# Will this change to a Trainium2 kernel pass its check?

The kernel runs 3 model parts in a row (electra, cnx2, lstm) on the 8 cores of one Trainium2 chip. It is written with Tile and Bass and kept as a source tree under src/, which a build step joins into one file. The check builds it, runs it in the instruction-level simulator with the race detector on, and compares the outputs with a reference. The source before the change passes.

## The change

~~~diff
--- a/src/cnx2/ffn.py
+++ b/src/cnx2/ffn.py
@@ -8,10 +8,10 @@
 def up(env, s, b):
     nc, a, pe, act, dve, pool = env.nc, env.arena, s.pe, s.act, s.dve, s.pool
     s.need(nc.tensor, f"c_wup{b}")
-    for k in range(KT):
+    for k in range(KT if b == 0 else 0):
         heat(env, s.take((k // 2, k % 2)), 1)
     ps = [s.take(bank)[:, PAD:PAD + POS] for bank in UP]
-    heat(env, a.banks[3][:, 0, :], 4)
+    heat(env, a.banks[3][:, 0, :], 0 if b == 0 else 3)
     hall = [a[f"c_hall{h}"][:].rearrange("p r (k t) -> p r k t", k=HK) for h in range(2)]
     def part(m, h):
         for i in range(HK):
--- a/src/common/heat.py
+++ b/src/common/heat.py
@@ -1,5 +1,5 @@
 def heat(env, bank, n):
-    nc, a = env.nc, env.arena
+    nc, a, mm = env.nc, env.arena, None
     for _ in range(n):
         mm = nc.tensor.matmul(bank, lhsT=a["ones"][:], rhs=a["heat"][:], start=True, stop=True)
     return mm
--- a/src/electra/rows.py
+++ b/src/electra/rows.py
@@ -7,7 +7,7 @@
 from src.electra.config import D, EPS, HEADS, KEEP
 Act = mybir.ActivationFunctionType
 HALF = D // 2
-def between(env, s):
+def between(env, s, loads):
     nc, a, vec, x1, pool = env.nc, env.arena, env.arena["e_vec"], env.arena["e_x1"], s.pool
     columns.turn(env, s, "e_stage", 16, (0, 1), "col_a")
     edge_masks(env, s)
@@ -15,6 +15,7 @@
     s.note("e_x1", (pool, pool(nc.gpsimd.tensor_tensor(out=x1[:], in0=a["e_res"][:], in1=vec[:, 0, :], op=Op.add))))
     pool(nc.gpsimd.tensor_tensor(out=a["e_bias"][:], in0=vec[:, 2, :], in1=vec[:, 3, :], op=Op.add))
     s.done(pool, pool.n, "e_res", "e_bias")
+    env.stream.issue_pool(s, loads)
     prepare.cols(env, s, 0, (0, 1))
     prepare.diagonals(env, s, 0, 0, 3)
 def normalize(env, s, parts, residual):
--- a/src/lstm/layer.py
+++ b/src/lstm/layer.py
@@ -1,12 +1,13 @@
+from src.common.heat import heat
 from src.lstm import prepare, rows
-from src.lstm.config import GROUP, STEPS
+from src.lstm.config import GROUP, SLOTS, STEPS
 from src.lstm.post import Post
 from src.lstm.recur import Recurrence
 PLAN = {
-    4: ["0.project"], 5: ["0.share_x", "0.stats"], 6: ["0.turn"], 8: ["1.project"], 9: ["1.share_x", "1.stats"], 10: ["1.turn"], 11: ["0.up"],
+    4: ["0.project"], 5: ["0.share_x", "0.stats"], 6: ["0.turn"], 7: ["0.up"], 8: ["0.down", "1.project"], 9: ["0.share_parts", "1.share_x", "1.stats"],
+    10: ["0.total", "1.turn"], 11: ["0.share_out", "1.up"],
 }
-TAIL = ["2.project", "0.down", "2.share_x", "0.share_parts", "1.up", "2.stats", "2.turn", "1.down", "1.share_parts", "2.up", "0.total", "2.down", "2.share_parts",
-        "0.share_out", "1.total", "1.share_out", "2.total", "2.share_out"]
+TAIL = ["2.project", "2.share_x", "1.down", "1.share_parts", "2.stats", "2.turn", "2.up", "1.total", "2.down", "2.share_parts", "1.share_out", "2.total", "2.share_out"]
 SENDS = ("share_x", "share_parts", "share_out")
 def run(env, s):
     posts, rec = [Post(env, s, g) for g in range(3)], Recurrence(env, s)
@@ -43,8 +44,12 @@
     rec.cell(i)
     if i + 1 < STEPS:
         rec.bias(i + 1)
-        rec.gates_x(i + 1)
+        rec.gates_x(i + 1, range(0, 8))
     rec.share(i)
+    if i + 1 < STEPS:
+        rec.gates_x(i + 1, range(8, SLOTS))
+    if i < 4 or i in (5, 9):
+        heat(env, s.take((3, 0)), 4)
     for name in names:
         if name.split(".")[1] not in SENDS:
             stage(posts, name)
@@ -52,8 +57,8 @@
         rows.turn(env, s, i)
     if i in (1, 2, 7):
         posts[{1: 0, 2: 1, 7: 2}[i]].residual()
-    if i == 3:
+    if i == 1:
         prepare.mlp_bias(env, s)
-    if i in (3, 5, 7):
-        prepare.mlp_gain(env, s, range(2 * (i - 3), 2 * (i - 1)))
+    if i in (2, 3, 4, 5, 6, 7):
+        prepare.mlp_gain(env, s, range(2 * (i - 2), 2 * (i - 1)))
 
--- a/src/lstm/loads.py
+++ b/src/lstm/loads.py
@@ -12,8 +12,8 @@
 def w_in(env):
     src = env.ins["lstm_w_in"].rearrange("(k p) (g u) -> p k g u", p=128, g=4)[:, :, :, bass.ds(env.pid["sp"] * UNITS, UNITS)]
     return [Load("l_win", env.arena["l_win"][:, 6 * h:6 * h + 6, g, :], src[:, 6 * h:6 * h + 6, g, :]) for g in range(4) for h in range(2)]
-def w_back(env):
-    src = env.ins["lstm_w_back"].rearrange("(r s q) (g u) -> s g r q u", r=8, s=SLOTS, q=16, g=4)[:, :, :, :, bass.ds(env.pid["sp"] * UNITS, UNITS)]
+def w_back(env, queue="sp"):
+    src = env.ins["lstm_w_back"].rearrange("(r s q) (g u) -> s g r q u", r=8, s=SLOTS, q=16, g=4)[:, :, :, :, bass.ds(env.pid[queue] * UNITS, UNITS)]
     return [Load("l_wback", env.arena["l_wback"][:, s, g, :], src[s, g]) for s in range(SLOTS) for g in range(4)]
 def mlp_small(env):
     a, ins = env.arena, env.ins
--- a/src/lstm/recur.py
+++ b/src/lstm/recur.py
@@ -13,23 +13,23 @@
         return self.env.arena.banks[0][:, i % 2, 0:G]
     def gates(self, i, lhs, w, slots, start=False, stop=False):
         ps = self.bank(i)
-        for c in range(slots):
+        for c in slots:
             for j in range(CT):
                 mm = self.env.nc.tensor.matmul(ps[BATCH * j:BATCH * j + BATCH, :].rearrange("p (g v) -> p g v", g=4), lhsT=lhs(c),
-                                               rhs=w(c)[:, :, V * j:V * j + V], start=start and c == 0, stop=stop and c == slots - 1)
+                                               rhs=w(c)[:, :, V * j:V * j + V], start=start and c == 0, stop=stop and c == SLOTS - 1)
         return mm
     def bias(self, i):
         a = self.env.arena
         self.s.take((0, i % 2))
-        return self.gates(i, lambda c: a["part"][:], lambda c: a["l_bin"][:], 1, start=True)
-    def gates_x(self, i, stop=False):
+        return self.gates(i, lambda c: a["part"][:], lambda c: a["l_bin"][:], [0], start=True)
+    def gates_x(self, i, slots=range(SLOTS), stop=False):
         a = self.env.arena
-        return self.gates(i, lambda c: a["y1t"][:, c % 6, BATCH * i:BATCH * i + BATCH], lambda c: a["l_win"][:, c, :, :], SLOTS, stop=stop)
+        return self.gates(i, lambda c: a["y1t"][:, c % 6, BATCH * i:BATCH * i + BATCH], lambda c: a["l_win"][:, c, :, :], slots, stop=stop)
     def gates_h(self, i, stop=True):
         a, nc = self.env.arena, self.env.nc
         if i in self.arrived:
             self.mails[(i - 1) % 2].arrived.hold(nc.tensor, self.arrived[i])
-        mm = self.gates(i, lambda c: a["l_hT"][:, i, BATCH * c:BATCH * c + BATCH], lambda c: a["l_wback"][:, weight_slot(c), :, :], SLOTS, stop=stop)
+        mm = self.gates(i, lambda c: a["l_hT"][:, i, BATCH * c:BATCH * c + BATCH], lambda c: a["l_wback"][:, weight_slot(c), :, :], range(SLOTS), stop=stop)
         self.ready = self.s.pe(mm) if stop else None
     def cell(self, i):
         env, s, nc, a = self.env, self.s, self.env.nc, self.env.arena
--- a/src/schedule.py
+++ b/src/schedule.py
@@ -28,8 +28,8 @@
     issue(s, eloads.second(env) + mixed(wide[0:5], thin[0:10]))
     qkv.run(env, s)
     attend.run(env, s)
-    rows.between(env, s)
-    issue(s, eloads.third(env) + cloads.weights(env, 0) + mixed(cloads.weights(env, 1), thin[10:16]) + mixed(wide[5:], thin[16:]) + lloads.initial(env),
+    rows.between(env, s, lloads.w_back(env, "pool")[10:28])
+    issue(s, eloads.third(env) + cloads.weights(env, 0) + mixed(cloads.weights(env, 1), thin[28:34]) + mixed(wide[5:], thin[34:]) + lloads.initial(env),
           gate=s.board["e_mixR"][0])
     marks = rows.mix_out(env, s)
     hid = ffn.up(env, s, marks)
~~~

## Review

The diff moves part of the w_back loads onto a Pool queue, reorders LSTM post stages, cuts heating matmuls in src/cnx2/ffn.py and adds some in src/lstm/layer.py. What does src/schedule.py issue, in which order, and what do thin and wide hold?

~~~text
$ cat -n src/schedule.py | sed -n '1,70p'
1	from src.cnx2 import layer as cnx2
2	from src.cnx2 import loads as cloads
3	from src.cnx2 import prepare as cprep
4	from src.common import columns, constants, exchange
5	from src.common.lines import section
6	from src.common.map import place
7	from src.electra import attend, ffn, leave, qkv, rows
8	from src.electra import loads as eloads
9	from src.lstm import layer as lstm
10	from src.lstm import loads as lloads
11	from src.lstm import prepare
12	from src.lstm import rows as lrows
13	def mixed(wide, thin):
14	    n, out = -(-len(thin) // len(wide)), []
15	    for i, load in enumerate(wide):
16	        out += [load, *thin[n * i:n * i + n]]
17	    return out
18	def electra(env, s):
19	    issue = env.stream.issue
20	    x, small = eloads.first(env)
21	    issue(s, x)
22	    issue(s, small, queue=env.nc.scalar)
23	    constants.build(env, s, 3072)
24	    exchange.hello(env, s)
25	    env.read_core_index()
26	    env.stream.issue_pool(s, eloads.rows(env), columns.loads(env, "e_stage", eloads.vectors(env)), cloads.small(env, 0), cloads.small(env, 1), lloads.state(env))
27	    wide, thin = lloads.w_in(env), lloads.w_back(env)
28	    issue(s, eloads.second(env) + mixed(wide[0:5], thin[0:10]))
29	    qkv.run(env, s)
30	    attend.run(env, s)
31	    rows.between(env, s)
32	    issue(s, eloads.third(env) + cloads.weights(env, 0) + mixed(cloads.weights(env, 1), thin[10:16]) + mixed(wide[5:], thin[16:]) + lloads.initial(env),
33	          gate=s.board["e_mixR"][0])
34	    marks = rows.mix_out(env, s)
35	    hid = ffn.up(env, s, marks)
36	    cprep.cols(env, s, 1, (2, 0))
37	    prepare.initial(env, s, (2, 1))
38	    cprep.diagonals(env, s, 0, 3, 7)
39	    leave.turn(env, s, ffn.down(env, s, hid))
40	    return lloads.mlp_small(env) + lloads.mlp(env)
41	def run(env):
42	    place(env.arena)
43	    constants.identity(env)
44	    with section(env, "main") as s:
45	        left = electra(env, s)
46	        cnx2.run(env, s, left)
47	        posts = lstm.run(env, s)
48	        banks = [b[:] for b in env.arena.banks]
49	        for line in (s.pe, s.act, s.dve):
50	            s.done(line, line.n, *banks)
51	    leave.store(env)
52	    lrows.store(env)
53	    for p in posts:
54	        p.store()
~~~

schedule.py line 27 shows wide as w_in and thin as w_back; the change places entries 10 to 27 of w_back on the pool path after rows.between starts. Where are issue_pool and Load defined, and which lines name issue_pool?

~~~text
$ grep -rnE 'issue_pool|class |def issue|stream|\.pid|l_wback|l_win' src
src/electra/rows.py:14:    env.stream.hold(nc.gpsimd, "e_res", "e_vec")
src/electra/rows.py:37:    env.stream.hold(nc.tensor, "e_wo")
src/electra/ffn.py:32:    env.stream.hold(nc.tensor, "e_brow", "e_wup")
src/electra/ffn.py:54:    env.stream.hold(nc.tensor, "e_wdown")
src/electra/loads.py:2:from src.common.stream import Load
src/electra/loads.py:19:    a, ins, pid = env.arena, env.ins, env.pid["sp"]
src/electra/qkv.py:9:    pe, act, dve, hold = s.pe, s.act, s.dve, env.stream.hold
src/cnx2/layer.py:11:        env.stream.issue(s, [loads.pop(0) for _ in range(min(n, len(loads)))], gate=(mail.arrived, mail.arrived.n))
src/cnx2/ffn.py:47:    env.stream.hold(nc.tensor, f"c_wdown{b}")
src/cnx2/prepare.py:20:    env.stream.hold(nc.tensor, f"c_wup{b}")
src/cnx2/loads.py:2:from src.common.stream import Load
src/schedule.py:19:    issue = env.stream.issue
src/schedule.py:26:    env.stream.issue_pool(s, eloads.rows(env), columns.loads(env, "e_stage", eloads.vectors(env)), cloads.small(env, 0), cloads.small(env, 1), lloads.state(env))
src/common/arena.py:10:class Arena:
src/common/lines.py:2:class Line:
src/common/lines.py:11:class Section:
src/common/stream.py:3:class Load:
src/common/stream.py:6:class Stream:
src/common/stream.py:10:    def issue(self, s, loads, queue=None, gate=None):
src/common/stream.py:20:    def issue_pool(self, s, *groups):
src/common/constants.py:28:    m = s.pool(env.nc.gpsimd.tensor_copy(out=env.arena["edge"][:], in_=env.arena["edges"][:, bass.ds(env.pid["pool"], 2)]))
src/common/columns.py:2:from src.common.stream import Load
src/common/columns.py:13:    env.stream.hold(nc.tensor, stage)
src/common/env.py:3:from src.common.stream import Stream
src/common/env.py:4:class Env:
src/common/env.py:11:        self.stream = Stream(self)
src/common/env.py:13:        self.pid = {}
src/common/env.py:15:        self.pid = {"sp": self.nc.sync.partition_id(), "pool": self.nc.gpsimd.partition_id()}
src/common/exchange.py:3:class Mail:
src/lstm/recur.py:8:class Recurrence:
src/lstm/recur.py:27:        return self.gates(i, lambda c: a["y1t"][:, c % 6, BATCH * i:BATCH * i + BATCH], lambda c: a["l_win"][:, c, :, :], SLOTS, stop=stop)
src/lstm/recur.py:32:        mm = self.gates(i, lambda c: a["l_hT"][:, i, BATCH * c:BATCH * c + BATCH], lambda c: a["l_wback"][:, weight_slot(c), :, :], SLOTS, stop=stop)
src/lstm/recur.py:64:        s.done(s.pe, s.pe.n, "l_hT", "l_wback", "l_win", "y1t", "l_bin", "part", "l_h")
src/lstm/layer.py:28:        env.stream.hold(nc.tensor, "l_bin", "l_win", "l_wback")
src/lstm/plan.py:3:RECUR = [("l_win", (128, SLOTS, 4, UNITS), BF16), ("l_wback", (128, SLOTS, 4, UNITS), BF16)]
src/lstm/prepare.py:6:    env.stream.hold(nc.gpsimd, "l_h0")
src/lstm/prepare.py:18:    env.stream.hold(nc.vector, "l_c0")
src/lstm/prepare.py:26:    env.stream.hold(nc.tensor, "l_wmup")
src/lstm/post.py:8:class Post:
src/lstm/post.py:28:        src = a["l_y1r"][:, g, bass.ds(self.env.pid["pool"] % 4 * UNITS, UNITS)]
(53 lines in all)
~~~

The grep named src/common/stream.py lines 3 to 20 for Load, Stream, issue and issue_pool, and holds of l_wback in src/lstm/layer.py line 28. Which semaphore and which count does issue_pool use, and does hold wait for both pool and sync queues?

~~~text
$ cat -n src/common/stream.py | sed -n '1,60p'
1	RING = 12
2	LOADED = 16
3	class Load:
4	    def __init__(self, name, dst, src):
5	        self.name, self.dst, self.src = name, dst, src
6	class Stream:
7	    def __init__(self, env):
8	        self.env, self.at, self.own, self.here = env, 0, 0, {}
9	        self.ring = [env.tc.alloc_semaphore(f"load{i}") for i in range(RING)]
10	    def issue(self, s, loads, queue=None, gate=None):
11	        eng = queue or self.env.nc.sync
12	        if gate and loads:
13	            gate[0].hold(eng, gate[1])
14	        for load in loads:
15	            slot, turn = self.at % RING, self.at // RING
16	            self.at += 1
17	            if turn:
18	                eng.wait_ge(self.ring[slot], LOADED * turn)
19	            self.start(s, eng, load, self.ring[slot], LOADED * (turn + 1))
20	    def issue_pool(self, s, *groups):
21	        for group in groups:
22	            self.own += 1
23	            sem = self.env.tc.alloc_semaphore(f"pload{self.own}")
24	            for load in group:
25	                self.start(s, self.env.nc.gpsimd, load, sem, LOADED * len(group))
26	    def start(self, s, eng, load, sem, count):
27	        eng.dma_start(out=load.dst, in_=load.src).then_inc(sem, LOADED)
28	        self.here.setdefault(load.name, {})[sem.num] = (sem, count)
29	        s.done_at.setdefault((sem, count), []).append(self.env.arena[load.name][:])
30	    def hold(self, engine, *names, first=None):
31	        for name in names:
32	            for sem, count in [*self.here[name].values()][:first]:
33	                engine.wait_ge(sem, count)
~~~

stream.py line 23 gives each pool group its own semaphore and lines 30 to 33 make hold wait for both queues. The grep also named Line and Section in src/common/lines.py. How do lines and sections number their marks, and what do need, done and take wait on?

~~~text
$ cat -n src/common/lines.py | sed -n '1,80p'
1	from contextlib import contextmanager
2	class Line:
3	    def __init__(self, tc, name, step=1, fresh=False):
4	        self.sem, self.step, self.n, self.name = tc.alloc_semaphore(name, fresh=fresh), step, 0, name
5	    def __call__(self, inst):
6	        inst.then_inc(self.sem, self.step)
7	        self.n += self.step
8	        return self.n
9	    def hold(self, engine, mark):
10	        engine.wait_ge(self.sem, mark)
11	class Section:
12	    def __init__(self, env, done):
13	        self.env, self.done_at, self.board, self.credit = env, done, {}, {}
14	        self.pe, self.act, self.dve, self.pool = env.lines
15	    def done(self, line, mark, *names):
16	        whole = [self.env.arena[n][:] if isinstance(n, str) else self.env.arena.pair_of(n) for n in names]
17	        self.done_at.setdefault((line.sem, mark), []).extend(whole)
18	    def close_lines(self):
19	        for line in (*self.env.lines, *self.env.transfers):
20	            if line.n:
21	                self.done_at.setdefault((line.sem, line.n), [])
22	    def note(self, name, *marks):
23	        self.board[name] = marks
24	    def need(self, engine, *names):
25	        for name in names:
26	            for line, mark in self.board[name]:
27	                line.hold(engine, mark)
28	    def meet(self, *engines):
29	        for engine in engines:
30	            for line in self.env.lines:
31	                line.hold(engine, line.n)
32	    def give(self, bank, line, mark):
33	        self.credit[bank] = (line, mark)
34	    def take(self, bank):
35	        if bank in self.credit:
36	            line, mark = self.credit.pop(bank)
37	            line.hold(self.env.nc.tensor, mark)
38	        return self.env.arena.banks[bank[0]][:, bank[1], :]
39	@contextmanager
40	def section(env, name):
41	    done = {}
42	    with env.tc.tile_critical(name=name, done=done):
43	        sec = Section(env, done)
44	        yield sec
45	        sec.close_lines()
~~~

Hazards open: w_back bytes shared with live tiles without the e_mixR gate, LSTM stage order. schedule.py line 6 imports place from src.common.map, and w_back's destination decides the first hazard. Where does place put l_wback, and which tiles precede it there?

~~~text
$ cat -n src/common/map.py | sed -n '1,80p'
1	from src.cnx2 import plan as cnx2
2	from src.common import constants
3	from src.electra import plan as electra
4	from src.lstm import plan as lstm
5	def place(a):
6	    small = a.stack(0, constants.PLAN + cnx2.CONSTS + cnx2.SHARED + lstm.CONSTS)
7	    weights = a.stack(small, electra.WEIGHTS)
8	    assert a.stack(small, lstm.MLP + lstm.POST_ROWS) <= weights
9	    kept = a.stack(weights, electra.KEPT + cnx2.MAIL + cnx2.KEPT)
10	    state = a.stack(kept, lstm.STATE)
11	    bridge = a.stack(state, electra.CONSTS + electra.BRIDGE)
12	    work = max(a.stack(bridge, electra.FRONT), a.stack(bridge, electra.BACK), a.stack(state, cnx2.WORK))
13	    cweights = a.stack(work, cnx2.WEIGHTS)
14	    assert a.stack(work, lstm.POST) <= cweights
15	    end = a.stack(cweights, lstm.RECUR)
16	    print("arena:", a.base, small, weights, kept, state, bridge, work, cweights, end)
~~~

The map puts RECUR last, from cweights to end, so the w_back bytes lie beyond the other stacks of place. The diff reorders PLAN and TAIL and the step body. What does src/lstm/layer.py run at each step, and which order do the stages and steps keep before the change?

~~~text
$ cat -n src/lstm/layer.py | sed -n '1,60p'
1	from src.lstm import prepare, rows
2	from src.lstm.config import GROUP, STEPS
3	from src.lstm.post import Post
4	from src.lstm.recur import Recurrence
5	PLAN = {
6	    4: ["0.project"], 5: ["0.share_x", "0.stats"], 6: ["0.turn"], 8: ["1.project"], 9: ["1.share_x", "1.stats"], 10: ["1.turn"], 11: ["0.up"],
7	}
8	TAIL = ["2.project", "0.down", "2.share_x", "0.share_parts", "1.up", "2.stats", "2.turn", "1.down", "1.share_parts", "2.up", "0.total", "2.down", "2.share_parts",
9	        "0.share_out", "1.total", "1.share_out", "2.total", "2.share_out"]
10	SENDS = ("share_x", "share_parts", "share_out")
11	def run(env, s):
12	    posts, rec = [Post(env, s, g) for g in range(3)], Recurrence(env, s)
13	    rows.gather(env, s)
14	    for i in range(STEPS):
15	        step(env, s, rec, posts, i)
16	    rec.close()
17	    rec.mails[(STEPS - 1) % 2].arrived.hold(env.nc.vector, rec.arrived[STEPS])
18	    posts[2].keep(STEPS - 1)
19	    for name in TAIL:
20	        stage(posts, name)
21	    return posts
22	def stage(posts, name):
23	    g, what = name.split(".")
24	    getattr(posts[int(g)], what)()
25	def step(env, s, rec, posts, i):
26	    nc, names = env.nc, PLAN.get(i, [])
27	    if i == 0:
28	        env.stream.hold(nc.tensor, "l_bin", "l_win", "l_wback")
29	        s.need(nc.tensor, "part", "l_start")
30	        rec.bias(0)
31	        rec.gates_h(0, stop=False)
32	        s.need(nc.tensor, "y1t_first")
33	        rec.ready = s.pe(rec.gates_x(0, stop=True))
34	        s.need(nc.tensor, "y1t")
35	    else:
36	        rec.gates_h(i)
37	        for e in (nc.vector, nc.gpsimd):
38	            rec.mails[(i - 1) % 2].arrived.hold(e, rec.arrived[i])
39	        posts[(i - 1) // GROUP].keep(i - 1)
40	    for name in names:
41	        if name.split(".")[1] in SENDS:
42	            stage(posts, name)
43	    rec.cell(i)
44	    if i + 1 < STEPS:
45	        rec.bias(i + 1)
46	        rec.gates_x(i + 1)
47	    rec.share(i)
48	    for name in names:
49	        if name.split(".")[1] not in SENDS:
50	            stage(posts, name)
51	    if i in (0, 1, 2):
52	        rows.turn(env, s, i)
53	    if i in (1, 2, 7):
54	        posts[{1: 0, 2: 1, 7: 2}[i]].residual()
55	    if i == 3:
56	        prepare.mlp_bias(env, s)
57	    if i in (3, 5, 7):
58	        prepare.mlp_gain(env, s, range(2 * (i - 3), 2 * (i - 1)))
~~~

The stages named in PLAN belong to Post, defined at src/lstm/post.py line 8. Which tiles, banks and exchanges does each stage use, and which board marks does it wait on?

~~~text
$ cat -n src/lstm/post.py | sed -n '1,80p'
1	from concourse import bass, mybir
2	from concourse.alu_op_type import AluOpType as Op
3	from src.common import norm
4	from src.common.arena import BF16
5	from src.common.exchange import Mail
6	from src.lstm.config import BATCH, EPS, H, ROWS, SLOTS, UNITS, weight_slot
7	Act = mybir.ActivationFunctionType
8	class Post:
9	    def __init__(self, env, s, g):
10	        self.env, self.s, self.g, self.a, self.nc = env, s, g, env.arena, env.nc
11	        self.x_mail, self.p_mail, self.o_mail = (Mail(env, f"l_{n}{g}") for n in ("x", "p", "o"))
12	    def note(self, key, line, m):
13	        self.s.note(f"{key}{self.g}", (line, m))
14	    def need(self, engine, *keys):
15	        self.s.need(engine, *(f"{key}{self.g}" for key in keys))
16	    def sent_before(self, key, engine):
17	        if self.g:
18	            self.s.need(engine, f"{key}{self.g - 1}")
19	    def keep(self, step):
20	        a, i = self.a, step % 4
21	        if i == 0 and self.g:
22	            self.s.need(self.nc.vector, f"l_tr_read{self.g - 1}")
23	        src = a["l_hT"][:, step + 1, :].rearrange("p (c b) -> p c b", b=BATCH)
24	        self.note("kept", self.s.dve, self.s.dve(self.nc.vector.tensor_copy(out=a["l_tr"][:, :, BATCH * i:BATCH * i + BATCH], in_=src)))
25	        self.s.done(self.s.dve, self.s.dve.n, "l_tr", "l_hT")
26	    def residual(self):
27	        a, g = self.a, self.g
28	        src = a["l_y1r"][:, g, bass.ds(self.env.pid["pool"] % 4 * UNITS, UNITS)]
29	        self.s.need(self.nc.gpsimd, f"l_y1r{g}")
30	        self.env.stream.hold(self.nc.gpsimd, "l_bo")
31	        if g == 2:
32	            self.s.need(self.nc.gpsimd, "x_sent0")
33	        self.note("xres", self.s.pool, self.s.pool(self.nc.gpsimd.tensor_tensor(out=a["l_xres"][:, g % 2, :], in0=src, in1=a["l_bo"][:], op=Op.add)))
34	        self.s.done(self.s.pool, self.s.pool.n, "l_y1r", "l_bo", "l_xres")
35	    def project(self):
36	        a, nc, s, g = self.a, self.nc, self.s, self.g
37	        ps, xo = s.take((2, 0))[:, 0:UNITS], a["l_xo"][:, g, :]
38	        self.need(nc.tensor, "kept")
39	        self.env.stream.hold(nc.tensor, "l_wo")
40	        for c in range(SLOTS):
41	            mm = nc.tensor.matmul(ps, lhsT=a["l_tr"][:, c, :], rhs=a["l_wo"][:, weight_slot(c), :], start=c == 0, stop=c == SLOTS - 1)
42	        m = s.pe(mm)
43	        s.pe.hold(nc.vector, m)
44	        self.note("l_tr_read", s.pe, m)
45	        self.need(nc.vector, "xres")
46	        x = s.dve(nc.vector.tensor_tensor(out=xo, in0=ps, in1=a["l_xres"][:, g % 2, :], op=Op.add))
47	        s.give((2, 0), s.dve, x)
48	        s.dve.hold(nc.gpsimd, x)
49	        self.sent_before("x_sent", nc.gpsimd)
50	        self.env.stream.hold(nc.gpsimd, "l_bmd")
51	        c = s.pool(nc.gpsimd.tensor_copy(out=a["l_xs"][:], in_=xo))
52	        self.note("xs", s.pool, c)
53	        s.pool.hold(nc.gpsimd, c)
54	        self.note("xo", s.pool, s.pool(nc.gpsimd.tensor_tensor(out=xo, in0=xo, in1=a["l_bmd"][:], op=Op.add)))
55	        s.done(s.pe, m, "l_tr", "l_wo")
56	        s.done(s.dve, x, "l_xres", "l_xo")
57	        s.done(s.pool, s.pool.n, "l_xo", "l_xs", "l_bmd")
58	    def share_x(self):
59	        self.need(self.nc.gpsimd, "xs")
60	        m = self.x_mail.send(self.env, self.a["l_xall"][:, self.g % 2, :, :], self.a["l_xs"][:], "repeat", "R p f -> S p R f")
61	        self.note("xall", self.x_mail.arrived, m)
62	        self.s.done(self.x_mail.arrived, m, "l_xall")
63	        self.note("x_sent", self.x_mail.sent, self.x_mail.sent.n)
64	        self.s.done(self.x_mail.sent, self.x_mail.sent.n, "l_xs")
65	    def stats(self):
66	        a, nc, s = self.a, self.nc, self.s
67	        x, mv = a["l_xall"][:, self.g % 2, :, :].rearrange("p r f -> p (r f)"), a["l_mv"][:, self.g % 2, :]
68	        self.need(nc.vector, "xall")
69	        for i in range(3):
70	            norm.row_chunk_stats(self.env, s, a["l_stats"][:], i, x[:, 512 * i:512 * i + 512])
71	        m = norm.row_scale(self.env, s, a["l_stats"][:], 3, mv, EPS, root="pool")
72	        self.note("scale", s.pool, m)
73	        s.done(s.dve, s.dve.n, "l_xall", "l_stats", "l_mv")
74	        s.done(s.pool, m, "l_mv", "half")
75	    def turn(self):
76	        a, nc, s = self.a, self.nc, self.s
77	        x, mv = a["l_xall"][:, self.g % 2, :, :].rearrange("p r f -> p (r f)"), a["l_mv"][:, self.g % 2, :]
78	        self.need(nc.vector, "scale")
79	        for h in range(2):
80	            m = norm.row_normal(self.env, s, a["l_nx"][:, 768 * h:768 * h + 768], x[:, 768 * h:768 * h + 768], mv)
~~~

The change splits gates_x around share in the step body. What do cell, share and the other methods of Recurrence in src/lstm/recur.py write, and on which waits?

~~~text
$ cat -n src/lstm/recur.py | sed -n '1,75p'
1	from concourse import mybir
2	from concourse.alu_op_type import AluOpType as Op
3	from src.common.arena import BF16
4	from src.common.exchange import Mail
5	from src.lstm.config import BATCH, CT, SLOTS, V, weight_slot
6	Act = mybir.ActivationFunctionType
7	G = 4 * V
8	class Recurrence:
9	    def __init__(self, env, s):
10	        self.env, self.s, self.mails = env, s, [Mail(env, f"l_h{i}") for i in range(2)]
11	        self.arrived, self.updated = {}, {}
12	    def bank(self, i):
13	        return self.env.arena.banks[0][:, i % 2, 0:G]
14	    def gates(self, i, lhs, w, slots, start=False, stop=False):
15	        ps = self.bank(i)
16	        for c in range(slots):
17	            for j in range(CT):
18	                mm = self.env.nc.tensor.matmul(ps[BATCH * j:BATCH * j + BATCH, :].rearrange("p (g v) -> p g v", g=4), lhsT=lhs(c),
19	                                               rhs=w(c)[:, :, V * j:V * j + V], start=start and c == 0, stop=stop and c == slots - 1)
20	        return mm
21	    def bias(self, i):
22	        a = self.env.arena
23	        self.s.take((0, i % 2))
24	        return self.gates(i, lambda c: a["part"][:], lambda c: a["l_bin"][:], 1, start=True)
25	    def gates_x(self, i, stop=False):
26	        a = self.env.arena
27	        return self.gates(i, lambda c: a["y1t"][:, c % 6, BATCH * i:BATCH * i + BATCH], lambda c: a["l_win"][:, c, :, :], SLOTS, stop=stop)
28	    def gates_h(self, i, stop=True):
29	        a, nc = self.env.arena, self.env.nc
30	        if i in self.arrived:
31	            self.mails[(i - 1) % 2].arrived.hold(nc.tensor, self.arrived[i])
32	        mm = self.gates(i, lambda c: a["l_hT"][:, i, BATCH * c:BATCH * c + BATCH], lambda c: a["l_wback"][:, weight_slot(c), :, :], SLOTS, stop=stop)
33	        self.ready = self.s.pe(mm) if stop else None
34	    def cell(self, i):
35	        env, s, nc, a = self.env, self.s, self.env.nc, self.env.arena
36	        ps, gc, m2 = self.bank(i), a["l_gc"], a["l_m"]
37	        iff, o = a["l_if"][:, i % 2, :], a["l_o"][:, i % 2, :]
38	        s.pe.hold(nc.scalar, self.ready)
39	        s.act(nc.scalar.activation(gc[:, 0:V], ps[:, 2 * V:3 * V], Act.Tanh))
40	        m = s.act(nc.scalar.activation(iff, ps[:, 0:2 * V], Act.Sigmoid))
41	        s.act.hold(nc.vector, m)
42	        p = s.dve(nc.vector.tensor_tensor(out=m2[:], in0=iff, in1=gc[:], op=Op.mult))
43	        s.give((0, i % 2), s.act, s.act(nc.scalar.activation(o, ps[:, 3 * V:4 * V], Act.Sigmoid)))
44	        s.dve.hold(nc.vector, p)
45	        u = s.dve(nc.vector.tensor_tensor(out=gc[:, V:2 * V], in0=m2[:, 0:V], in1=m2[:, V:2 * V], op=Op.add))
46	        s.dve.hold(nc.scalar, u)
47	        t = s.act(nc.scalar.activation(a["l_tc"][:], gc[:, V:2 * V], Act.Tanh))
48	        s.act.hold(nc.vector, t)
49	        self.updated[i] = s.dve(nc.vector.tensor_tensor(out=a["l_h"][:], in0=o, in1=a["l_tc"][:], op=Op.mult))
50	    def share(self, i):
51	        env, s, nc, a = self.env, self.s, self.env.nc, self.env.arena
52	        pt, hs, mail = s.take((1, i % 2))[0:V, :].bitcast(BF16)[:, 0:128], a["l_hs"][:, i % 2, :], self.mails[i % 2]
53	        s.dve.hold(nc.tensor, self.updated[i])
54	        m = s.pe(nc.tensor.transpose(pt, a["l_h"][:], a["ident"][:]))
55	        s.pe.hold(nc.vector, m)
56	        mail.sent.hold(nc.vector, mail.sent.n)
57	        m = s.dve(nc.vector.tensor_copy(out=hs, in_=pt))
58	        s.give((1, i % 2), s.dve, m)
59	        s.dve.hold(nc.gpsimd, m)
60	        dst = a["l_hT"][:, i + 1, :].rearrange("p (k f) -> p k f", k=3)
61	        self.arrived[i + 1] = mail.send(env, dst, hs, "repeat", "R (k q) f -> S (R q) k f", k=3, q=16)
62	    def close(self):
63	        s = self.s
64	        s.done(s.pe, s.pe.n, "l_hT", "l_wback", "l_win", "y1t", "l_bin", "part", "l_h")
65	        s.done(s.act, s.act.n, "l_if", "l_o", "l_gc", "l_tc")
66	        s.done(s.dve, s.dve.n, "l_if", "l_o", "l_gc", "l_m", "l_tc", "l_h", "l_hs")
67	        for mail in self.mails:
68	            mail.close(s, ["l_hT"], ["l_hs"])
~~~

The change moves mlp_bias to step 1 and mlp_gain to steps 2 to 7. Which tiles and banks do these functions in src/lstm/prepare.py use, and which loads do they hold for?

~~~text
$ cat -n src/lstm/prepare.py | sed -n '1,60p'
1	from src.common import columns, fold
2	from src.common.arena import BF16
3	from src.lstm.config import BATCH, SLOTS, V, weight_slot
4	def initial(env, s, bank):
5	    nc, a = env.nc, env.arena
6	    env.stream.hold(nc.gpsimd, "l_h0")
7	    h0 = a["l_h0p"][:].rearrange("b (s c) -> b s c", s=SLOTS)
8	    m = s.pool(nc.gpsimd.tensor_copy(out=h0.rearrange("b s (r q) -> b s r q", r=8), in_=a["l_h0"][:].rearrange("b (r s q) -> b s r q", r=8, q=16)))
9	    s.done(s.pool, m, "l_h0", "l_h0p")
10	    ps = s.take(bank).bitcast(BF16)
11	    s.pool.hold(nc.tensor, m)
12	    for c in range(SLOTS):
13	        mm = nc.tensor.transpose(ps[:, BATCH * c:BATCH * c + BATCH], h0[:, weight_slot(c), :], a["ident"][0:BATCH, 0:BATCH])
14	    m = s.pe(mm)
15	    s.pe.hold(nc.vector, m)
16	    m2 = s.dve(nc.vector.tensor_copy(out=a["l_hT"][:, 0, :], in_=ps[:, 0:SLOTS * BATCH]))
17	    s.give(bank, s.dve, m2)
18	    env.stream.hold(nc.vector, "l_c0")
19	    last = s.dve(nc.vector.tensor_copy(out=a["l_gc"][:, V:2 * V], in_=a["l_c0"][:]))
20	    s.note("l_start", (s.dve, last))
21	    s.done(s.pe, m, "l_h0p")
22	    s.done(s.dve, last, "l_c0")
23	def mlp_bias(env, s):
24	    nc, a, col = env.nc, env.arena, env.arena["l_col"]
25	    columns.turn(env, s, "l_stage", 27, (3, 1), "l_col", "l_colb")
26	    env.stream.hold(nc.tensor, "l_wmup")
27	    s.need(nc.tensor, "l_colb")
28	    m = fold.bias(env, s, a["l_wmup"], SLOTS, 3, a["l_colb"][:, 12:24], col[:, 24:27], a["l_bmup"][:], (3, 1))
29	    s.note("l_bmup", (s.dve, m))
30	    s.done(s.pe, s.pe.n, "l_colb")
31	    s.dve.hold(nc.gpsimd, m)
32	def mlp_gain(env, s, ks):
33	    m = fold.gain(env, s, env.arena["l_wmup"], env.arena["l_col"], ks, s.pool)
34	    s.note("l_wmup", (s.pool, m))
35	    s.done(s.pool, m, "l_wmup", "l_col")
~~~

In layer.py the stages run at line 50 before mlp_gain at line 58, and 0.up moves to step 7, where slots 10 and 11 are scaled. What does up wait on, and which l_wmup slots does it read?

~~~text
$ cat -n src/lstm/post.py | sed -n '75,154p'
75	    def turn(self):
76	        a, nc, s = self.a, self.nc, self.s
77	        x, mv = a["l_xall"][:, self.g % 2, :, :].rearrange("p r f -> p (r f)"), a["l_mv"][:, self.g % 2, :]
78	        self.need(nc.vector, "scale")
79	        for h in range(2):
80	            m = norm.row_normal(self.env, s, a["l_nx"][:, 768 * h:768 * h + 768], x[:, 768 * h:768 * h + 768], mv)
81	            s.dve.hold(nc.tensor, m)
82	            ps = s.take((2, h)).bitcast(BF16)
83	            for c in range(6):
84	                mm = nc.tensor.transpose(ps[:, 128 * c:128 * c + 128], a["l_nx"][:, 768 * h + 128 * c:768 * h + 128 * c + 128], a["ident"][:])
85	            m = s.pe(mm)
86	            out, src = a["l_nT"][:, self.g % 2, 6 * h:6 * h + 6, :], ps[:, 0:768].rearrange("p (c r) -> p c r", c=6)
87	            if h == 0:
88	                s.pe.hold(nc.scalar, m)
89	                self.note("nT0_", s.act, s.act(nc.scalar.activation(out, src, Act.Copy)))
90	                s.give((2, 0), s.act, s.act.n)
91	            else:
92	                s.pe.hold(nc.vector, m)
93	                self.note("nT1_", s.dve, s.dve(nc.vector.tensor_copy(out=out, in_=src)))
94	                s.give((2, 1), s.dve, s.dve.n)
95	        s.done(s.pe, s.pe.n, "l_nx", "ident")
96	        s.done(s.act, s.act.n, "l_nT")
97	        s.done(s.dve, s.dve.n, "l_nT", "l_nx", "l_mv", "l_xall")
98	    def up(self, ms=range(3)):
99	        a, nc, s = self.a, self.nc, self.s
100	        self.need(nc.tensor, "nT0_", "nT1_")
101	        s.need(nc.tensor, "l_wmup")
102	        s.need(nc.scalar, "l_bmup")
103	        for m in ms:
104	            ps = s.take((3, 0))[:, ROWS * m:ROWS * m + ROWS]
105	            for k in range(SLOTS):
106	                mm = nc.tensor.matmul(ps, lhsT=a["l_wmup"][:, k, 128 * m:128 * m + 128], rhs=a["l_nT"][:, self.g % 2, k, :], start=k == 0, stop=k == SLOTS - 1)
107	            s.pe.hold(nc.scalar, s.pe(mm))
108	            self.note("hid", s.act, s.act(nc.scalar.activation(a["l_hid"][:, m, :], ps, Act.Relu, bias=a["l_bmup"][:, m:m + 1])))
109	            s.give((3, 0), s.act, s.act.n)
110	        s.done(s.pe, s.pe.n, "l_nT", "l_wmup")
111	        s.done(s.act, s.act.n, "l_hid", "l_bmup")
112	    def down(self, ns=range(3)):
113	        a, nc, s = self.a, self.nc, self.s
114	        self.need(nc.tensor, "hid")
115	        self.env.stream.hold(nc.tensor, "l_wmdown")
116	        for e in (nc.scalar, nc.vector):
117	            self.sent_before("p_sent", e)
118	        for n in ns:
119	            bank = ((3, 1), (2, 0), (2, 1))[n]
120	            ps = s.take(bank)
121	            for m in range(3):
122	                mm = nc.tensor.matmul(ps, lhsT=a["l_hid"][:, m, :], rhs=a["l_wmdown"][:, m, 512 * n:512 * n + 512], start=m == 0, stop=m == 2)
123	            m = s.pe(mm)
124	            out = a["l_psend"][:, 512 * n:512 * n + 512]
125	            if n == 1:
126	                s.pe.hold(nc.scalar, m)
127	                self.note(f"part{n}_", s.act, s.act(nc.scalar.activation(out, ps, Act.Copy)))
128	                s.give(bank, s.act, s.act.n)
129	            else:
130	                s.pe.hold(nc.vector, m)
131	                self.note(f"part{n}_", s.dve, s.dve(nc.vector.tensor_copy(out=out, in_=ps)))
132	                s.give(bank, s.dve, s.dve.n)
133	        s.done(s.pe, s.pe.n, "l_hid", "l_wmdown")
134	        s.done(s.act, s.act.n, "l_psend")
135	        s.done(s.dve, s.dve.n, "l_psend")
136	    def share_parts(self):
137	        for n in range(3):
138	            self.need(self.nc.gpsimd, f"part{n}_")
139	        m = self.p_mail.send(self.env, self.a["l_precv"][:, self.g, :, :], self.a["l_psend"][:], "rearrange", "R p (S f) -> S p R f")
140	        self.note("precv", self.p_mail.arrived, m)
141	        self.s.done(self.p_mail.arrived, m, "l_precv")
142	        self.note("p_sent", self.p_mail.sent, self.p_mail.sent.n)
143	        self.s.done(self.p_mail.sent, self.p_mail.sent.n, "l_psend")
144	    def total(self):
145	        a, nc, s, g = self.a, self.nc, self.s, self.g
146	        ps = s.take((3, 0))[:, 0:UNITS]
147	        self.need(nc.tensor, "precv")
148	        for r in range(8):
149	            mm = nc.tensor.matmul(ps, lhsT=a["ident"][:], rhs=a["l_precv"][:, g, r, :], start=r == 0, stop=r == 7)
150	        m = s.pe(mm)
151	        s.pe.hold(nc.vector, m)
152	        self.need(nc.vector, "xo")
153	        self.sent_before("o_sent", nc.vector)
154	        self.note("own", s.dve, s.dve(nc.vector.tensor_tensor(out=a["l_own"][:], in0=ps, in1=a["l_xo"][:, g, :], op=Op.add)))
~~~

prepare.py lines 28 and 33 delegate to fold.bias and fold.gain, and mlp_gain scales l_wmup over ks on the pool line. Does fold.gain write l_wmup in place, and which waits does it and fold.bias set?

~~~text
$ cat -n src/common/fold.py | sed -n '1,16p'
1	from concourse.alu_op_type import AluOpType as Op
2	def bias(env, s, w, kt, mt, col, b_up, out, bank):
3	    nc, ps = env.nc, s.take(bank)
4	    for m in range(mt):
5	        for k in range(kt):
6	            mm = nc.tensor.matmul(ps[:, m:m + 1], lhsT=w[:, k, 128 * m:128 * m + 128], rhs=col[:, k:k + 1], start=k == 0, stop=k == kt - 1)
7	    m = s.pe(mm)
8	    s.pe.hold(nc.vector, m)
9	    m = s.dve(nc.vector.tensor_tensor(out=out, in0=ps[:, 0:mt], in1=b_up, op=Op.add))
10	    s.give(bank, s.dve, m)
11	    return m
12	def gain(env, s, w, col, ks, line):
13	    eng = env.nc.gpsimd if line is s.pool else env.nc.vector
14	    for k in ks:
15	        m = line(eng.tensor_scalar(out=w[:, k, :], in0=w[:, k, :], scalar1=col[:, k:k + 1], scalar2=None, op0=Op.mult))
16	    return m
~~~

post.py line 101 makes up need the latest l_wmup mark, and lines 105 and 106 read every slot k; fold.py line 15 writes w in place. The ranges of slots in the new mlp_gain run from 2*(i-2) to 2*(i-1) for i up to 7. What values do SLOTS, STEPS, GROUP and weight_slot have in src/lstm/config.py?

~~~text
$ cat -n src/lstm/config.py | sed -n '1,9p'
1	STEPS, BATCH, H = 12, 32, 1536
2	UNITS, CT, V = 192, 4, 48
3	SLOTS = 12
4	MID = 384
5	GROUP = 4
6	ROWS = GROUP * BATCH
7	EPS = 1e-5
8	def weight_slot(c):
9	    return 3 * (c % CT) + c // CT
~~~

The mark on l_wmup decides the main hazard. At step 7 the mark is that of step 6, so slots 10 and 11 look unguarded. What does the race detector find on l_wmup slots 10 and 11?

## Verdict

1. PLAN moves 0.up from step 11 to step 7. mlp_gain now scales two l_wmup slots in each of steps 2 to 7; slots 10 and 11 come at step 7.
2. layer.py runs non-send stages at lines 48 to 50 and mlp_gain at line 58, so 0.up is emitted before the last gain. Before the change, 0.up at step 11 followed the last gain at step 7, and its need met that mark.
3. post.py line 101 waits for the board mark, now that of step 6, covering slots 0 to 9. Lines 105 and 106 read slots 0 to 11 on PE. fold.py line 15 writes slots 10 and 11 in place on Pool. The step's Pool waits (arrived at line 38, share at recur.py line 59, residual) do not follow up's matmuls. The accesses are unordered: this should fire.
4. w_back on Pool: map.py line 15 places RECUR after the other stacks, so the lost e_mixR gate exposes no shared bytes. stream.py lines 23 to 33 give a separate semaphore, and hold waits on it.
5. Split gates_x keeps bias first and gates_h last on PE.
6. Open, weighed light: the Pool DMA queue depth.

Forecast: data race.

## The check

~~~text
tile_stack_electra_cnx2_lstm.py: 40 modules, 1522 lines
E   concourse.bass_interp.WorkerRaceCondition: Worker process crashed during simulation: 1 (exit code 1), 2 (exit code 1), 3 (exit code 1), 4 (exit code 1), 5 (exit code 1), 6 (exit code 1), 7 (exit code 1), 8 (exit code 1)
E   Worker 1 raised bass_rust.RaceCondition: Single-core race (core 0)
E   READ(timed_kernel/l_wmup_132) without proper synchronization with prior op WRITE(timed_kernel/l_wmup_132) which is Pool instruction #103, but this READ is only synchronized with Pool instructions through #101.
E   Prior Instruction I-2991 :  PL TensorScalarPtr out=[dt.bfloat16@timed_kernel/l_wmup_132_set+3840:[[4608, 128], [1, 384]]] in=[dt.bfloat16@timed_kernel/l_wmup_132_set+3840:[[4608, 128], [1, 384]], dt.float32@timed_kernel/l_col_123_set+10:[[27, 128], [1, 1]]] op0=AluOpType.mult reverse0=False op1=AluOpType.bypass reverse1=False apply_transpose=False is_tensor_scalar_addr=False is_scalar_tensor_tensor=False is_tensor_tensor_scan=False negate_second_output=False  update:S[pool]++1 layer=timed_kernel
E   Current Instruction I-2953 :  PE Matmult out=[dt.float32@pair3_set:[[1024, 128], [1, 128]]] in=[dt.bfloat16@timed_kernel/l_nT_138_set+1280:[[3072, 128], [1, 128]], dt.bfloat16@timed_kernel/l_wmup_132_set+3840:[[4608, 128], [1, 128]]] start_tensor_calc=False stop_tensor_calc=False tile_size=(128, 128) tile_position=(0, 0)  layer=timed_kernel
E   Prior WRITE AP: PhysicalAccessPattern(ap=[[4608, 128], [1, 384]], offset=3840, dtype=dt.bfloat16, dynamic_ap_info=None, memref='timed_kernel/l_wmup_132', memsetref='timed_kernel/l_wmup_132_set', shape_register=None, bass_ap=None)
E   Current READ AP: PhysicalAccessPattern(ap=[[4608, 128], [1, 128]], offset=3840, dtype=dt.bfloat16, dynamic_ap_info=None, memref='timed_kernel/l_wmup_132', memsetref='timed_kernel/l_wmup_132_set', shape_register=None, bass_ap=None)
E   Shadow view of prior WRITE:1666
E   Shadow view of current READ:1372
E   Prior Instruction Traceback:
E     File "test_sim_stack_electra_cnx2_lstm.py", line 1161, in test_tile_stack_electra_cnx2_lstm
E       _rtest()
E     File "test_sim_stack_electra_cnx2_lstm.py", line 867, in test_tile_stack_electra_cnx2_lstm
E       _ret = tile_stack_electra_cnx2_lstm_kernel(tc, ins, outs)
E     File "src/main.py:13, in tile_stack_electra_cnx2_lstm_kernel
E       schedule__run(common_env__Env(tc, ins, outs))
E     File "src/schedule.py:47, in schedule__run
E       posts = lstm_layer__run(env, s)
E     File "src/lstm/layer.py:16, in lstm_layer__run
E       lstm_layer__step(env, s, rec, posts, i)
E     File "src/lstm/layer.py:63, in lstm_layer__step
E       lstm_prepare__mlp_gain(env, s, range(2 * (i - 2), 2 * (i - 1)))
E     File "src/lstm/prepare.py:33, in lstm_prepare__mlp_gain
E       m = common_fold__gain(env, s, env.arena["l_wmup"], env.arena["l_col"], ks, s.pool)
E     File "src/common/fold.py:15, in common_fold__gain
E       m = line(eng.tensor_scalar(out=w[:, k, :], in0=w[:, k, :], scalar1=col[:, k:k + 1], scalar2=None, op0=common_fold__Op.mult))
E   Current Instruction Traceback:
E     File "test_sim_stack_electra_cnx2_lstm.py", line 1161, in test_tile_stack_electra_cnx2_lstm
E       _rtest()
E     File "test_sim_stack_electra_cnx2_lstm.py", line 867, in test_tile_stack_electra_cnx2_lstm
E       _ret = tile_stack_electra_cnx2_lstm_kernel(tc, ins, outs)
E     File "src/main.py:13, in tile_stack_electra_cnx2_lstm_kernel
E       schedule__run(common_env__Env(tc, ins, outs))
E     File "src/schedule.py:47, in schedule__run
E       posts = lstm_layer__run(env, s)
E     File "src/lstm/layer.py:16, in lstm_layer__run
E       lstm_layer__step(env, s, rec, posts, i)
E     File "src/lstm/layer.py:55, in lstm_layer__step
E       lstm_layer__stage(posts, name)
E     File "src/lstm/layer.py:25, in lstm_layer__stage
...
E     File "src/lstm/post.py:106, in up
E       mm = nc.tensor.matmul(ps, lhsT=a["l_wmup"][:, k, 128 * m:128 * m + 128], rhs=a["l_nT"][:, self.g % 2, k, :], start=k == 0, stop=k == lstm_config__SLOTS - 1)
E   caused by RuntimeError: in instruction I-2953: OpDebugInfo(OpDebugInfoData { op_name: None, tensorizer_id: None, filename: Some("tile_stack_electra_cnx2_lstm.py"), lineno: Some(1158), bass_funcname: Some("lstm_post__Post.up"), kernel_name: Some("test_tile_stack_electra_cnx2_lstm:timed_kernel"), 
E   (The other workers' errors are in this exception's `raised`, and on stderr.)
1 failed
~~~

## Finding the cause

The race detector confirmed the hazard: PE reads l_wmup at offset 3840 = 10 * 384, slot 10, synchronized through Pool instruction 101 while the gain is 103. What are the exact lines of the changed step body around the gain and bias, so that the gain can end before 0.up?

~~~text
$ cat -n src/lstm/layer.py | sed -n '26,64p'
26	def step(env, s, rec, posts, i):
27	    nc, names = env.nc, PLAN.get(i, [])
28	    if i == 0:
29	        env.stream.hold(nc.tensor, "l_bin", "l_win", "l_wback")
30	        s.need(nc.tensor, "part", "l_start")
31	        rec.bias(0)
32	        rec.gates_h(0, stop=False)
33	        s.need(nc.tensor, "y1t_first")
34	        rec.ready = s.pe(rec.gates_x(0, stop=True))
35	        s.need(nc.tensor, "y1t")
36	    else:
37	        rec.gates_h(i)
38	        for e in (nc.vector, nc.gpsimd):
39	            rec.mails[(i - 1) % 2].arrived.hold(e, rec.arrived[i])
40	        posts[(i - 1) // GROUP].keep(i - 1)
41	    for name in names:
42	        if name.split(".")[1] in SENDS:
43	            stage(posts, name)
44	    rec.cell(i)
45	    if i + 1 < STEPS:
46	        rec.bias(i + 1)
47	        rec.gates_x(i + 1, range(0, 8))
48	    rec.share(i)
49	    if i + 1 < STEPS:
50	        rec.gates_x(i + 1, range(8, SLOTS))
51	    if i < 4 or i in (5, 9):
52	        heat(env, s.take((3, 0)), 4)
53	    for name in names:
54	        if name.split(".")[1] not in SENDS:
55	            stage(posts, name)
56	    if i in (0, 1, 2):
57	        rows.turn(env, s, i)
58	    if i in (1, 2, 7):
59	        posts[{1: 0, 2: 1, 7: 2}[i]].residual()
60	    if i == 1:
61	        prepare.mlp_bias(env, s)
62	    if i in (2, 3, 4, 5, 6, 7):
63	        prepare.mlp_gain(env, s, range(2 * (i - 2), 2 * (i - 1)))
~~~

Lines 53 to 63 of layer.py showed the stages at line 55 ahead of mlp_gain at line 63, and mlp_bias at line 61 at step 1. The patch starts the gain one step earlier, at step 1 after mlp_bias. Does the kernel pass when slots 10 and 11 are scaled at step 6?

The race detector names a PE read of l_wmup at offset 3840 in Post.up (post.py line 106) that is synchronized with Pool through instruction 101, while the write of those bytes is Pool instruction 103. Offset 3840 is 10 * 384, slot 10. The change moved 0.up to step 7 and spread the gain over steps 2 to 7, with slots 10 and 11 scaled at step 7. In step, layer.py line 55 emits 0.up before line 63 emits that gain, so the need on l_wmup at post.py line 101 resolves to the mark left at step 6, which covers slots 0 to 9. Before the change 0.up came at step 11, after the last gain at step 7, and its need covered every slot that up reads.

~~~diff
--- a/src/lstm/layer.py
+++ b/src/lstm/layer.py
@@ -59,6 +59,6 @@
         posts[{1: 0, 2: 1, 7: 2}[i]].residual()
     if i == 1:
         prepare.mlp_bias(env, s)
-    if i in (2, 3, 4, 5, 6, 7):
-        prepare.mlp_gain(env, s, range(2 * (i - 2), 2 * (i - 1)))
+    if i in (1, 2, 3, 4, 5, 6):
+        prepare.mlp_gain(env, s, range(2 * (i - 1), 2 * i))
 
~~~

The race on l_wmup likely goes away, since the six calls at steps 1 to 6 scale slots 0 to 11, and the need of 0.up at step 7 then meets the mark of step 6. The gain at step 1 follows the Pool hold at the end of mlp_bias. The check likely passes.

~~~text
tile_stack_electra_cnx2_lstm.py: 40 modules, 1522 lines
Relative error of output 0 in the simulator: 4.167e-03
Relative error of output 1 in the simulator: 5.174e-03
Relative error of output 2 in the simulator: 6.087e-03
1 passed
~~~

## Why

In src/lstm/layer.py the change moved 0.up from step 11 to step 7 and left the gain of l_wmup slots 10 and 11 at step 7, where step emits the stages before mlp_gain. The need on l_wmup in Post.up therefore met the Pool mark noted at step 6, while its matmuls read all 12 slots. The RaceCondition named a PE read at offset 3840, which is 10 * 384, synchronized through Pool instruction 101 although the write was 103. Shifting the gain to steps 1 to 6, with nothing else altered, made the check pass, which bears the mechanism out.

In these runs, the need on l_wmup in 0.up held where the last mlp_gain was emitted before 0.up, and failed where 0.up was emitted first and found an earlier mark on the board.

Read before the verdict: src/schedule.py:1-70, src/common/stream.py:1-60, src/common/lines.py:1-80, src/common/map.py:1-80, src/lstm/layer.py:1-60, src/lstm/post.py:1-80, src/lstm/recur.py:1-75, src/lstm/prepare.py:1-60, src/lstm/post.py:75-154, src/common/fold.py:1-16, src/lstm/config.py:1-9.
